# Will this change to a Trainium2 kernel pass its check?

The kernel runs 3 model parts in a row (pe, gru, lumina) on the 8 cores of one Trainium2 chip. It is written with Tile and Bass and kept as a source tree under src/, which a build step joins into one file. The check builds it, runs it in the instruction-level simulator with the race detector on, and compares the outputs with a reference. The source before the change passes.

## The change

~~~diff
--- a/src/lumina/mod.py
+++ b/src/lumina/mod.py
@@ -7,7 +7,7 @@
 def product(nc, a, t, k, s, stream, tk):
     pe = nc.tensor
     stream.need(pe, tk["cond"])
-    s.ct.up(pe.transpose(a.bank_bf(3, 12), t["lvrow"][:, :], k.ident[0:12, 0:12]))
+    s.ct.up(pe.transpose(a.bank_bf(2, 12), t["lvrow"][:, :], k.ident[0:12, 0:12]))
     s.cs.wait(pe, 1)
     for ch in range(c.K):
         stream.need(pe, tk["w_mod"][ch // 4])
@@ -16,7 +16,7 @@
     s.md.up(last)
 def silu(nc, a, t, s):
     s.ct.wait(nc.scalar, 1)
-    s.cs.up(nc.scalar.activation(t["condb"][:, :], a.bank_bf(3, 12), AF.Silu))
+    s.cs.up(nc.scalar.activation(t["condb"][:, :], a.bank_bf(2, 12), AF.Silu))
 def add_bias(nc, a, t, s, stream, tk):
     s.md.wait(nc.vector, 1)
     for n in range(3):
--- a/src/pe/back.py
+++ b/src/pe/back.py
@@ -3,10 +3,11 @@
 from src.pe import ln_m, load, mlp, proj
 def section(tc, a, t, k, ins, stream, tk):
     nc = tc.nc
-    s = sems(tc, "pb", "bb pp px ct cs md mv pj xa st ag fi fm fo ve rs hr tr h2 xm up ge dn fy y fin")
+    s = sems(tc, "pb", "vt vec bb pp px ct cs md mv pj xa st ag fi fm fo ve rs hr tr h2 xm up ge dn fy y fin")
     done = {}
     a.used.clear()
     with tc.tile_critical(name="pe_back", done=done):
+        ln_m.vectors(nc, a, t, k, s, stream, tk)
         mod.product(nc, a, t, k, s, stream, tk)
         proj.project(nc, a, t, s, "g")
         proj.project(nc, a, t, s, "e")
@@ -22,6 +23,7 @@
         for i in range(mlp.M):
             last = mlp.down_e(nc, a, t, i)
         s.dn.up(last)
+        ln_m.store_vectors(nc, a, t, s)
         mod.silu(nc, a, t, s)
         for own in "ge":
             ln_m.store(nc, a, t, s, nc.scalar, own)
--- a/src/pe/front.py
+++ b/src/pe/front.py
@@ -3,9 +3,9 @@
 from src.lumina import load as l_load
 from src.pe import attention, ln_a, load, proj, qkv
 from src.pe import config as c
-PE = "H12 T0 H2 T1 H2 X T2 H1 B T3 H1 C K0 T4 Q0 T5 k0 V0 T6 q0 V1 T7 K1 T8 Q1 T9 k1 V2 q1 V3 K2 Q2 k2 V4 q2"
-ACT = "T0 W T1 D T2 T3 C K0 T4 Q0 T5 V0 T6 V1 T7 K1 T8 Q1 T9 V2 V3 K2 Q2 V4"
-DVE = "A S0 G0 S1 N0 G1 S2 N1 W G2 X S3 N2 B G3 S4 N3 G4 S5 N4 G5 S6 N5 G6 k0 S7 N6 G7 q0 S8 N7 G8 S9 N8 G9 N9 k1 q1 k2 q2"
+PE = "H12 T0 H2 T1 H1 C T2 H1 T3 B K0 T4 Q0 T5 k0 V0 T6 q0 V1 T7 K1 T8 Q1 T9 k1 V2 q1 V3 K2 Q2 k2 V4 q2"
+ACT = "T0 D T1 W T2 C T3 B K0 T4 Q0 T5 V0 T6 V1 T7 K1 T8 Q1 T9 V2 V3 K2 Q2 V4"
+DVE = "S0 G0 S1 N0 G1 S2 N1 G2 A S3 N2 G3 W S4 N3 G4 S5 N4 G5 S6 N5 G6 S7 N6 G7 S8 N7 G8 k0 S9 N8 G9 q0 N9 k1 q1 k2 q2"
 UNIT = {"K": lambda g: 2 * g, "Q": lambda g: 2 * g + 1}
 def steps(order):
     for step in order.split():
@@ -26,8 +26,6 @@
                 ln_a.transpose(nc, a, t, k, s, i)
             elif op == "H":
                 warm(nc, a, t, i)
-            elif op == "X":
-                ln_a.vectors(nc, a, t, k, s, stream, tk)
             elif op == "B":
                 ln_a.biases(nc, a, t, s, stream, tk)
             elif op == "C":
@@ -45,6 +43,8 @@
                 ln_a.scale_weights(nc, t, s, stream, tk, nc.scalar, range(4))
             elif op == "T":
                 ln_a.evacuate(nc, a, t, s, i)
+            elif op == "B":
+                ln_a.store_biases(nc, a, t, s, stream, tk)
             elif op == "C":
                 qkv.table_copies(nc, a, t, s)
             elif op == "V":
@@ -62,10 +62,6 @@
                 ln_a.scale_weights(nc, t, s, stream, tk, nc.vector, range(4, 8))
             elif op == "A":
                 ln_a.gain(nc, t, s, stream, tk)
-            elif op == "X":
-                ln_a.store_vectors(nc, a, t, s)
-            elif op == "B":
-                ln_a.store_biases(nc, a, t, s)
             else:
                 qkv.combine(nc, a, t, s, UNIT[op.upper()](i))
         attention.programs(nc, a, t, k, s)
--- a/src/pe/ln_a.py
+++ b/src/pe/ln_a.py
@@ -4,39 +4,34 @@
 AF = mybir.ActivationFunctionType
 ALU = mybir.AluOpType
 def gain(nc, t, s, stream, tk):
-    for ticket in tk["gb"]:
-        stream.need(nc.vector, ticket)
-    s.vec.up(nc.vector.tensor_copy(t["vec"][:, 50:58], t["gb_a"][:, 0, :]))
-def vectors(nc, a, t, k, s, stream, tk):
-    for ticket in tk["vec"]:
-        stream.need(nc.tensor, ticket)
-    s.vt.up(nc.tensor.transpose(a.bank_bf(7, 64)[:, 0:50], t["vrow"][:, :], k.ident[0:50, 0:50]))
-def store_vectors(nc, a, t, s):
-    s.vt.wait(nc.vector, 1)
-    s.vec.up(nc.vector.tensor_copy(t["vec"][:, 0:50], a.bank_bf(7, 64)[:, 0:50]))
+    stream.need(nc.vector, tk["gb"][0])
+    s.vec.up(nc.vector.tensor_copy(t["gain"][:, :], t["gb_a"][:, 0, :]))
 def biases(nc, a, t, s, stream, tk):
     pe = nc.tensor
-    for ticket in tk["gb"] + tk["w"] + [tk["bv"]]:
+    for ticket in [tk["gb"][1]] + tk["w"] + [tk["bv"]]:
         stream.need(pe, ticket)
+    s.cs.wait(pe, 2)
     b_a = t["gb_a"][:, 1, :]
     for m in range(2):
         for ch in range(c.K):
-            pe.matmul(a.bank(6, 1, at=m), lhsT=t["wraw"][:, m, ch, :], rhs=b_a[:, ch : ch + 1], start=ch == 0, stop=ch == c.K - 1)
-    row = a.bank(6, 128, rows=slice(0, 1), at=64)
+            pe.matmul(a.bank(7, 1, at=m), lhsT=t["wraw"][:, m, ch, :], rhs=b_a[:, ch : ch + 1], start=ch == 0, stop=ch == c.K - 1)
+    row = a.bank(7, 128, rows=slice(0, 1), at=64)
     for ch in range(c.K):
         pe.matmul(row, lhsT=b_a[:, ch : ch + 1], rhs=t["wraw"][:, 2, ch, :], start=ch == 0, stop=False)
     s.bm.up(pe.matmul(row, lhsT=t["ones"][0:1, 0:1], rhs=t["bvraw"][:, :], start=False, stop=True))
-def store_biases(nc, a, t, s):
-    s.bm.wait(nc.vector, 1)
-    s.vec.wait(nc.vector, 2)
-    s.be.up(nc.vector.tensor_tensor(out=t["beff"][:, 0:2], in0=a.bank(6, 2), in1=t["vec"][:, 0:2], op=ALU.add))
-    s.be.up(nc.vector.tensor_copy(t["bvrow"][:, :], a.bank(6, 128, rows=slice(0, 1), at=64)))
+def store_biases(nc, a, t, s, stream, tk):
+    for ticket in tk["bqk"]:
+        stream.need(nc.scalar, ticket)
+    s.bm.wait(nc.scalar, 1)
+    for m in range(2):
+        s.be.up(nc.scalar.activation(t["beff"][:, m : m + 1], a.bank(7, 1, at=m), AF.Identity, bias=t["bqk"][:, m : m + 1]))
+    s.be.up(nc.scalar.copy(t["bvrow"][:, :], a.bank(7, 128, rows=slice(0, 1), at=64)))
 def scale_weights(nc, t, s, stream, tk, eng, chunks):
     s.vec.wait(eng, 1)
     for ticket in tk["w"]:
         stream.need(eng, ticket)
     for ch in chunks:
-        out, w, g = t["wqkv"][:, :, ch, :], t["wraw"][:, :, ch, :], t["vec"][:, 50 + ch : 51 + ch]
+        out, w, g = t["wqkv"][:, :, ch, :], t["wraw"][:, :, ch, :], t["gain"][:, ch : ch + 1]
         if eng is nc.scalar:
             s.ws.up(eng.activation(out, w, AF.Copy, scale=g))
         else:
@@ -54,12 +49,12 @@
     s.rs.up(norm.rstd(nc, t["mv"][:, i, 1:2], t["rs"][:, i : i + 1], k.mhalf[:, 0:1], c.EPS, s.ve))
 def normalize(nc, t, s, i):
     s.rs.wait(nc.vector, i + 1)
-    s.tr.wait(nc.vector, i - 1)
-    s.hr.up(norm.normalize(nc, t["hrow"][:, i % 2, :], t["x"][:, i, :], t["mv"][:, i, 0:1], t["rs"][:, i : i + 1]))
+    s.tr.wait(nc.vector, i - 2)
+    s.hr.up(norm.normalize(nc, t[f"hrow{i % 3}"][:, :], t["x"][:, i, :], t["mv"][:, i, 0:1], t["rs"][:, i : i + 1]))
 def transpose(nc, a, t, k, s, i):
     s.hr.wait(nc.tensor, i + 1)
     s.ht.wait(nc.tensor, i - 1)
-    ps, h = a.bank_bf(i % 2), t["hrow"][:, i % 2, :]
+    ps, h = a.bank_bf(i % 2), t[f"hrow{i % 3}"]
     for ch in range(c.K):
         last = nc.tensor.transpose(ps[:, 128 * ch : 128 * ch + 128], h[:, ch :: c.K], k.ident)
     s.tr.up(last)
--- a/src/pe/ln_m.py
+++ b/src/pe/ln_m.py
@@ -5,6 +5,13 @@
 AF = mybir.ActivationFunctionType
 ALU = mybir.AluOpType
 SLOT = {"g": 10, "e": 11}
+def vectors(nc, a, t, k, s, stream, tk):
+    for ticket in tk["vec"]:
+        stream.need(nc.tensor, ticket)
+    s.vt.up(nc.tensor.transpose(a.bank_bf(3, 48, at=64), t["vrow"][:, :], k.ident[0:48, 0:48]))
+def store_vectors(nc, a, t, s):
+    s.vt.wait(nc.scalar, 1)
+    s.vec.up(nc.scalar.copy(t["vec"][:, :], a.bank_bf(3, 48, at=64)))
 def mv(t, own):
     return t["mv"][0 : OWN[own], SLOT[own], :]
 def rs(t, own):
@@ -54,13 +61,14 @@
             if j % 2:
                 s.tr.up(last)
 def scale(nc, t, s, eng, ch, out, ps):
-    g, b = t["vec"][:, 2 + ch : 3 + ch], t["vec"][:, 10 + ch : 11 + ch]
+    g, b = t["vec"][:, ch : ch + 1], t["vec"][:, 8 + ch : 9 + ch]
     if eng is nc.scalar:
         s.h2.up(eng.activation(out, ps, AF.Identity, bias=b, scale=g))
     else:
         s.h2.up(eng.tensor_scalar(out, ps, g, b, ALU.mult, ALU.add))
 def store(nc, a, t, s, eng, own):
     on_act = eng is nc.scalar
+    s.vec.wait(eng, 1)
     if own == "g":
         s.tr.wait(eng, 2 if on_act else 1)
         for ch in range(5, 8) if on_act else range(5):
--- a/src/pe/load.py
+++ b/src/pe/load.py
@@ -1,7 +1,7 @@
 from concourse import bass
 from src.common import rope
 from src.pe import config as c
-VECS = (("pe_b_q", 0, 1), ("pe_b_k", 1, 1), ("pe_g_m", 2, 8), ("pe_b_m", 10, 8), ("pe_b_up", 18, 32))
+VECS = (("pe_g_m", 0, 8), ("pe_b_m", 8, 8), ("pe_b_up", 16, 32))
 BC = ("pe_ls_a", "pe_b_o", "pe_ls_m", "pe_b_down")
 def first(nc, t, ins, stream):
     k = {}
@@ -9,12 +9,12 @@
     x = ins["pe_x"].rearrange("(n p) d -> p n d", p=128)
     for i in range(c.TILES):
         k["x", i] = stream.load(sp, t["x"][:, i, :], x[:, i, :])
-        if i == 1:
+        if i == 3:
             k["w"] = [stream.load(sp, t["wraw"][:, m, :, :], ins[name].rearrange("(p j) n -> p j n", j=8)) for m, name in enumerate(("pe_w_q", "pe_w_k", "pe_w_v"))]
+    k["cs"] = [x for j, name in enumerate(("pe_cos", "pe_sin")) for x in rope.load(stream, act, ins[name], t["csrow"], j, ((0, 4), (512, 4), (1024, 2)))]
     k["gb"] = [stream.load(act, t["gb_a"][:, j, :], ins[name].rearrange("(p j) -> p j", j=8)) for j, name in enumerate(("pe_g_a", "pe_b_a"))]
-    k["cs"] = [x for j, name in enumerate(("pe_cos", "pe_sin")) for x in rope.load(stream, act, ins[name], t["csrow"], j, ((0, 4), (512, 4), (1024, 2)))]
+    k["bqk"] = [stream.load(act, t["bqk"][:, j : j + 1], ins[name].rearrange("(p o) -> p o", o=1)) for j, name in enumerate(("pe_b_q", "pe_b_k"))]
     k["bv"] = stream.load(act, t["bvraw"][:, :], ins["pe_b_v"][:].partition_broadcast(1))
-    k["vec"] = [stream.load(act, t["vrow"][row : row + n, :], ins[name].rearrange("(c p) -> c p", p=128)) for name, row, n in VECS]
     return k
 def own_rows(nc, t, ins, pid):
     g = ins["pe_x"][c.FIRST :, :].rearrange("(t s) d -> t s d", t=c.STEPS)
@@ -24,8 +24,9 @@
         nc.sync.dma_start(out=t["xo_e"][64 * n : 64 * n + 64, :], in_=ins["pe_x"][bass.ds(pid * 64, 64), 512 * n : 512 * n + 512])
 def second(nc, t, ins, stream, tk):
     k = {}
-    for ticket in tk["w"] + tk["cs"] + tk["vec"]:
+    for ticket in tk["w"] + tk["cs"] + tk["gb"] + tk["bqk"] + [tk["bv"]]:
         stream.need(nc.sync, ticket)
+    k["vec"] = [stream.load(nc.sync, t["vrow"][row : row + n, :], ins[name].rearrange("(c p) -> c p", p=128)) for name, row, n in VECS]
     k["bc"] = [stream.load(nc.sync, t["bc_g"][:, j, :], ins[name][:].partition_broadcast(128)) for j, name in enumerate(BC)]
     k["bc_e"] = []
     for n in range(2):
--- a/src/pe/mlp.py
+++ b/src/pe/mlp.py
@@ -22,7 +22,7 @@
     s.up.up(last)
 def gelu(nc, a, t, s, m):
     s.up.wait(nc.scalar, m + 1)
-    s.ge.up(nc.scalar.activation(t["hid"][:, m, :], a.bank(UP_BANKS[m % 4], 160), AF.Gelu_apprx_tanh, bias=t["vec"][:, 18 + m : 19 + m]))
+    s.ge.up(nc.scalar.activation(t["hid"][:, m, :], a.bank(UP_BANKS[m % 4], 160), AF.Gelu_apprx_tanh, bias=t["vec"][:, 16 + m : 17 + m]))
 def down_g(nc, a, t, s, stream, tk, n):
     for i, m in enumerate(ORDER):
         s.ge.wait(nc.tensor, m + 1)
--- a/src/pe/plan.py
+++ b/src/pe/plan.py
@@ -4,14 +4,18 @@
     "hT": ("A", 20480, (128, 8, 1280), BF),
     "wraw": ("A", 40960, (128, 3, 8, 128), BF),
     "wqkv": ("A", 47104, (128, 3, 8, 128), BF),
-    "hrow": ("A", 53248, (128, 2, 1024), BF),
+    "hrow0": ("A", 53248, (128, 1024), BF),
+    "hrow1": ("A", 55296, (128, 1024), BF),
+    "hrow2": ("D", 30720, (128, 1024), BF),
     "qk0": ("A", 57344, (128, 2, 1280), BF),
     "csrow": ("A", 62464, (128, 2, 10, 32), BF),
     "w_down": ("A", 0, (128, 32, 1024), BF),
     "w_up": ("B", 0, (128, 8, 4096), BF),
     "w_o": ("C", 0, (128, 8, 1024), BF),
     "csdup": ("D", 19456, (128, 2, 10, 128), BF),
-    "vec": ("D", 3136, (128, 66), F32),
+    "vec": ("D", 3136, (128, 48), F32),
+    "gain": ("D", 3328, (128, 8), F32),
+    "bqk": ("D", 3872, (128, 2), BF),
     "gb_a": ("D", 3424, (128, 2, 8), BF),
     "mv": ("D", 3456, (128, 16, 2), F32),
     "rs": ("D", 3584, (128, 16), F32),
@@ -43,7 +47,7 @@
     "xb_e": ("D", 59392, (128, 512), F32),
     "h2T": ("D", 61440, (128, 8, 160), BF),
     "ones": ("D", 64000, (128, 128), BF),
-    "vrow": ("D", 64256, (50, 128), BF),
+    "vrow": ("D", 64256, (48, 128), BF),
     "hid": ("D", 4096, (128, 32, 160), BF),
     "bb_g": ("D", 19456, (96, 1024), F32),
     "bb_e": ("D", 23552, (128, 512), F32),
--- a/src/pe/qkv.py
+++ b/src/pe/qkv.py
@@ -14,7 +14,6 @@
 BLOCKS = ((0, 4, 2, 6, 0), (512, 4, 3, 7, 0), (1024, 2, 4, 5, 0))
 def table_transposes(nc, a, t, k, s):
     s.cd.wait(nc.tensor, 4)
-    s.be.wait(nc.tensor, 2)
     for j in range(2):
         tile = 0
         for at, w, *banks in BLOCKS:
@@ -62,7 +61,7 @@
 def values(nc, a, t, s, v):
     s.ws.wait(nc.tensor, 8)
     s.ht.wait(nc.tensor, 2 * v + 2)
-    s.cs.wait(nc.tensor, 2)
+    s.be.wait(nc.tensor, 3)
     s.vv.wait(nc.tensor, v - 1)
     for i in range(2):
         ps = a.bank(6 + v % 2, 128, at=128 * i)
~~~

## Review

The diff reorders the three engine lists in src/pe/front.py and moves bias work to bank 7 and to the scalar engine. This read asks which semaphores front.py declares, how each letter maps to a call, and what H, the warm step beside the new C and B, is given.

~~~text
$ cat -n src/pe/front.py | sed -n '1,75p'
1	from src.common.sems import sems
2	from src.common.warm import warm
3	from src.lumina import load as l_load
4	from src.pe import attention, ln_a, load, proj, qkv
5	from src.pe import config as c
6	PE = "H12 T0 H2 T1 H2 X T2 H1 B T3 H1 C K0 T4 Q0 T5 k0 V0 T6 q0 V1 T7 K1 T8 Q1 T9 k1 V2 q1 V3 K2 Q2 k2 V4 q2"
7	ACT = "T0 W T1 D T2 T3 C K0 T4 Q0 T5 V0 T6 V1 T7 K1 T8 Q1 T9 V2 V3 K2 Q2 V4"
8	DVE = "A S0 G0 S1 N0 G1 S2 N1 W G2 X S3 N2 B G3 S4 N3 G4 S5 N4 G5 S6 N5 G6 k0 S7 N6 G7 q0 S8 N7 G8 S9 N8 G9 N9 k1 q1 k2 q2"
9	UNIT = {"K": lambda g: 2 * g, "Q": lambda g: 2 * g + 1}
10	def steps(order):
11	    for step in order.split():
12	        yield step[0], int(step[1:] or 0)
13	def section(tc, a, t, k, ins, stream):
14	    nc = tc.nc
15	    s = sems(tc, "pf", "vt vec bm be ws st ag ve rs hr tr ht cd ct cs pj qb rt t1 ro pv vv s mx nm nt st2 ex po ln rc nd pp wo fin")
16	    done = {}
17	    a.used.clear()
18	    with tc.tile_critical(name="pe_front", done=done):
19	        tk = load.first(nc, t, ins, stream)
20	        nc.scalar.preload_act_table_set("natural_log_exp_and_others")
21	        tk |= load.second(nc, t, ins, stream, tk)
22	        for i in range(c.TILES):
23	            ln_a.rstd(nc, t, k, s, i)
24	        for op, i in steps(PE):
25	            if op == "T":
26	                ln_a.transpose(nc, a, t, k, s, i)
27	            elif op == "H":
28	                warm(nc, a, t, i)
29	            elif op == "X":
30	                ln_a.vectors(nc, a, t, k, s, stream, tk)
31	            elif op == "B":
32	                ln_a.biases(nc, a, t, s, stream, tk)
33	            elif op == "C":
34	                qkv.table_transposes(nc, a, t, k, s)
35	            elif op == "V":
36	                qkv.values(nc, a, t, s, i)
37	            elif op in "KQ":
38	                qkv.project(nc, a, t, s, UNIT[op](i))
39	            else:
40	                qkv.rotate(nc, a, t, k, s, UNIT[op.upper()](i))
41	        for op, i in steps(ACT):
42	            if op == "D":
43	                qkv.duplicate(nc, t, s, stream, tk)
44	            elif op == "W":
45	                ln_a.scale_weights(nc, t, s, stream, tk, nc.scalar, range(4))
46	            elif op == "T":
47	                ln_a.evacuate(nc, a, t, s, i)
48	            elif op == "C":
49	                qkv.table_copies(nc, a, t, s)
50	            elif op == "V":
51	                qkv.store_values(nc, a, t, s, i)
52	            else:
53	                qkv.add_bias(nc, a, t, s, UNIT[op](i))
54	        for op, i in steps(DVE):
55	            if op == "S":
56	                ln_a.stats(nc, t, s, stream, tk, i)
57	            elif op == "G":
58	                ln_a.aggregate(nc, t, s, i)
59	            elif op == "N":
60	                ln_a.normalize(nc, t, s, i)
61	            elif op == "W":
62	                ln_a.scale_weights(nc, t, s, stream, tk, nc.vector, range(4, 8))
63	            elif op == "A":
64	                ln_a.gain(nc, t, s, stream, tk)
65	            elif op == "X":
66	                ln_a.store_vectors(nc, a, t, s)
67	            elif op == "B":
68	                ln_a.store_biases(nc, a, t, s)
69	            else:
70	                qkv.combine(nc, a, t, s, UNIT[op.upper()](i))
71	        attention.programs(nc, a, t, k, s)
72	        s.vv.wait(nc.sync, 5)
73	        s.ro.wait(nc.sync, 6)
74	        tk["w_down"] = load.down(nc, t, ins, stream, 1)
75	        tk |= l_load.modulation(nc, t, ins, stream)
~~~

front.py line 28 hands the warm step the arena a and its count, and line 34 sends C to qkv.table_transposes, which loses its be wait in the diff. This read asks which banks the table transposes, copies, projections and values use and what each waits for.

~~~text
$ cat -n src/pe/qkv.py | sed -n '1,80p'
1	from concourse import mybir
2	from src.common import rope
3	from src.pe import config as c
4	AF = mybir.ActivationFunctionType
5	ALU = mybir.AluOpType
6	def unit(m):
7	    at, n = c.GROUPS[m // 2]
8	    return (0 if m % 2 else 1), at, n, ("QT" if m % 2 else "KT")
9	def duplicate(nc, t, s, stream, tk):
10	    for ticket in tk["cs"]:
11	        stream.need(nc.scalar, ticket)
12	    for made in rope.duplicate(nc, t["csrow"], t["csdup"], c.TILES):
13	        s.cd.up(made)
14	BLOCKS = ((0, 4, 2, 6, 0), (512, 4, 3, 7, 0), (1024, 2, 4, 5, 0))
15	def table_transposes(nc, a, t, k, s):
16	    s.cd.wait(nc.tensor, 4)
17	    s.be.wait(nc.tensor, 2)
18	    for j in range(2):
19	        tile = 0
20	        for at, w, *banks in BLOCKS:
21	            for n in range(w):
22	                last = rope.transpose(nc, t["csdup"], j, tile, w, n, k.ident, a.bank(banks[j], 128 * w))
23	                tile += 1
24	        s.ct.up(last)
25	def table_copies(nc, a, t, s):
26	    for j, out in enumerate(("cosT", "sinT")):
27	        s.ct.wait(nc.scalar, j + 1)
28	        nc.scalar.copy(t[out][:, 0:1024], a.bank(BLOCKS[0][2 + j], 1024))
29	        s.cs.up(nc.scalar.copy(t[out][:, 1024:1280], a.bank(BLOCKS[2][2 + j], 256)))
30	def project(nc, a, t, s, m):
31	    col, at, n, _ = unit(m)
32	    s.ws.wait(nc.tensor, 8)
33	    s.ht.wait(nc.tensor, (at + n) // 128)
34	    s.cs.wait(nc.tensor, 2)
35	    s.qb.wait(nc.tensor, m - 1)
36	    ps = a.bank(2 + m % 2, n)
37	    for ch in range(c.K):
38	        last = nc.tensor.matmul(ps, lhsT=t["wqkv"][:, col, ch, :], rhs=t["hT"][:, ch, at : at + n], start=ch == 0, stop=ch == c.K - 1)
39	    s.pj.up(last)
40	def add_bias(nc, a, t, s, m):
41	    col, at, n, _ = unit(m)
42	    s.be.wait(nc.scalar, 2)
43	    s.pj.wait(nc.scalar, m + 1)
44	    s.qb.up(nc.scalar.activation(t["qk0"][:, col, at : at + n], a.bank(2 + m % 2, n), AF.Identity, bias=t["beff"][:, col : col + 1]))
45	def rotate(nc, a, t, k, s, m):
46	    col, at, n, _ = unit(m)
47	    s.qb.wait(nc.tensor, m + 1)
48	    s.cs.wait(nc.tensor, 2)
49	    s.t1.wait(nc.tensor, m - 1)
50	    s.rt.up(nc.tensor.matmul(a.bank(4 + m % 2, n), lhsT=k.rot, rhs=t["qk0"][:, col, at : at + n], start=True, stop=True))
51	def combine(nc, a, t, s, m):
52	    col, at, n, out = unit(m)
53	    cols = slice(at, at + n)
54	    tmp, dst = t["rope_tmp"][:, m % 2, 0:n], t[out][:, cols]
55	    s.cs.wait(nc.vector, 2)
56	    s.qb.wait(nc.vector, m + 1)
57	    nc.vector.tensor_tensor(out=dst, in0=t["qk0"][:, col, cols], in1=t["cosT"][:, cols], op=ALU.mult)
58	    s.rt.wait(nc.vector, m + 1)
59	    s.t1.up(nc.vector.tensor_tensor(out=tmp, in0=a.bank(4 + m % 2, n), in1=t["sinT"][:, cols], op=ALU.mult))
60	    s.t1.wait(nc.vector, m + 1)
61	    s.ro.up(nc.vector.tensor_tensor(out=dst, in0=dst, in1=tmp, op=ALU.add))
62	def values(nc, a, t, s, v):
63	    s.ws.wait(nc.tensor, 8)
64	    s.ht.wait(nc.tensor, 2 * v + 2)
65	    s.cs.wait(nc.tensor, 2)
66	    s.vv.wait(nc.tensor, v - 1)
67	    for i in range(2):
68	        ps = a.bank(6 + v % 2, 128, at=128 * i)
69	        for ch in range(c.K):
70	            nc.tensor.matmul(ps, lhsT=t["hT"][:, ch, 128 * (2 * v + i) : 128 * (2 * v + i) + 128], rhs=t["wqkv"][:, 2, ch, :], start=ch == 0, stop=False)
71	        last = nc.tensor.matmul(ps, lhsT=t["ones"][0:1, :], rhs=t["bvrow"][:, :], start=False, stop=True)
72	    s.pv.up(last)
73	def store_values(nc, a, t, s, v):
74	    s.pv.wait(nc.scalar, v + 1)
75	    out = t["V"][:, 2 * v : 2 * v + 2, :].rearrange("p n (x d) -> p n x d", x=3)[:, :, 0::2, :]
76	    s.vv.up(nc.scalar.copy(out, a.bank(6 + v % 2, 256).rearrange("p (n x d) -> p n x d", n=2, x=2)))
~~~

front.py lines 27 and 28 call warm with the arena, and the new PE list in the diff puts H1 after T2 and C. This search asks where warm is defined and called and where the bank helpers bank and bank_bf are defined, so that its bank can be compared with C and B.

~~~text
$ grep -rnE 'def warm|warm\(|def bank|def bank_bf|class Arena|used' src
src/pe/front.py:17:    a.used.clear()
src/pe/front.py:28:                warm(nc, a, t, i)
src/pe/back.py:8:    a.used.clear()
src/common/warm.py:1:def warm(nc, a, t, n, bank=7, times=4):
src/common/arena.py:9:    def __init__(self, used):
src/common/arena.py:11:        self.used = used
src/common/arena.py:13:        self.used.add(name)
src/common/arena.py:15:class Arena:
src/common/arena.py:22:        self.used = set()
src/common/arena.py:23:        self.t = Tensors(self.used)
src/common/arena.py:34:    def bank(self, i, cols=BANK, rows=slice(0, 128), at=0):
src/common/arena.py:37:        self.used.add(i // 2)
src/common/arena.py:39:    def bank_bf(self, i, cols=2 * BANK, rows=slice(0, 128), at=0):
src/common/arena.py:48:        names = [n for n in self.used if n not in but]
~~~

The grep placed warm at src/common/warm.py:1 with a default bank of 7, and bank at src/common/arena.py:34. qkv.py line 14 names bank 7 for sine block 512, and line 22 hands that bank to the table transposes. This read asks whether the warm step writes bank 7 and whether anything waits before it.

~~~text
$ cat -n src/common/warm.py | sed -n '1,10p'
1	def warm(nc, a, t, n, bank=7, times=4):
2	    ones = t["ones"][:, :].unsqueeze(1).broadcast_to([128, times, 128])
3	    for _ in range(n):
4	        last = nc.tensor.matmul(a.bank(bank, 128 * times).rearrange("p (n c) -> p n c", n=times), lhsT=t["ones"][:, :], rhs=ones, start=True, stop=True)
5	    return last
~~~

warm.py line 4 writes 128*times columns of bank 7, 512 with the default 4, and warm.py holds no wait. The grep placed bank at arena.py:34. This read asks how bank and bank_bf turn an index and an offset into PSUM columns, and whether the 1024-column read of qkv.py line 28 crosses from bank 6 into 7.

~~~text
$ cat -n src/common/arena.py | sed -n '1,56p'
1	from concourse import mybir
2	BF = mybir.dt.bfloat16
3	F32 = mybir.dt.float32
4	SIZE = {BF: 2, F32: 4}
5	REGIONS = {"A": (0, 65536), "B": (65536, 65536), "C": (131072, 16384), "D": (147456, 65344)}
6	TOTAL = 212800
7	BANK = 512
8	class Tensors(dict):
9	    def __init__(self, used):
10	        super().__init__()
11	        self.used = used
12	    def __getitem__(self, name):
13	        self.used.add(name)
14	        return super().__getitem__(name)
15	class Arena:
16	    def __init__(self, nc):
17	        self.nc = nc
18	        base = -(-nc.sbuf_base // 32) * 32
19	        self.slab = nc.alloc_sbuf_tensor("arena_slab", [128, TOTAL], mybir.dt.uint8)
20	        self.base = base
21	        self.pairs = [nc.alloc_psum_tensor(f"banks{2 * i}{2 * i + 1}", [128, 2 * BANK], F32) for i in range(4)]
22	        self.used = set()
23	        self.t = Tensors(self.used)
24	    def place(self, plan):
25	        for name, (region, offset, shape, dtype) in plan.items():
26	            start, room = REGIONS[region]
27	            size = SIZE[dtype]
28	            for n in shape[1:]:
29	                size *= n
30	            assert offset % 32 == 0 and offset + size <= room, (name, offset, size, room)
31	            assert name not in self.t, name
32	            self.t[name] = self.nc.alloc_sbuf_tensor_at(name, list(shape), dtype, offset=self.base + start + offset)
33	        return self.t
34	    def bank(self, i, cols=BANK, rows=slice(0, 128), at=0):
35	        start = BANK * (i % 2) + at
36	        assert start + cols <= 2 * BANK
37	        self.used.add(i // 2)
38	        return self.pairs[i // 2][rows, start : start + cols]
39	    def bank_bf(self, i, cols=2 * BANK, rows=slice(0, 128), at=0):
40	        return self.bank(i, cols // 2, rows, at // 2).bitcast(BF)
41	    def whole(self, *names):
42	        out = []
43	        for n in names:
44	            x = self.pairs[n] if isinstance(n, int) else dict.__getitem__(self.t, n)
45	            out.append(x[tuple(slice(None) for _ in x.shape)])
46	        return out
47	    def touched(self, *but):
48	        names = [n for n in self.used if n not in but]
49	        return self.whole(*sorted(names, key=str))
~~~

arena.py lines 34 to 38 make banks 6 and 7 one pair of 1024 columns, so qkv.py line 28 with j equal to 1 reads both banks whole. For the SBUF hazard, this read asks which tiles in plan.py share bytes with hrow2, gain, bqk, vec and vrow as the diff places them.

~~~text
$ cat -n src/pe/plan.py | sed -n '1,70p'
1	from src.common.arena import BF, F32
2	PLAN = {
3	    "x": ("A", 0, (128, 10, 1024), BF),
4	    "hT": ("A", 20480, (128, 8, 1280), BF),
5	    "wraw": ("A", 40960, (128, 3, 8, 128), BF),
6	    "wqkv": ("A", 47104, (128, 3, 8, 128), BF),
7	    "hrow": ("A", 53248, (128, 2, 1024), BF),
8	    "qk0": ("A", 57344, (128, 2, 1280), BF),
9	    "csrow": ("A", 62464, (128, 2, 10, 32), BF),
10	    "w_down": ("A", 0, (128, 32, 1024), BF),
11	    "w_up": ("B", 0, (128, 8, 4096), BF),
12	    "w_o": ("C", 0, (128, 8, 1024), BF),
13	    "csdup": ("D", 19456, (128, 2, 10, 128), BF),
14	    "vec": ("D", 3136, (128, 66), F32),
15	    "gb_a": ("D", 3424, (128, 2, 8), BF),
16	    "mv": ("D", 3456, (128, 16, 2), F32),
17	    "rs": ("D", 3584, (128, 16), F32),
18	    "beff": ("D", 3648, (128, 4), F32),
19	    "raw": ("D", 3680, (128, 2, 12), F32),
20	    "mx": ("D", 3776, (128, 2, 2, 3), F32),
21	    "tiny": ("D", 3840, (128, 4), F32),
22	    "cosT": ("D", 4096, (128, 1280), BF),
23	    "sinT": ("D", 6656, (128, 1280), BF),
24	    "QT": ("D", 9216, (128, 1280), BF),
25	    "KT": ("D", 11776, (128, 1280), BF),
26	    "V": ("D", 14336, (128, 10, 192), BF),
27	    "bvrow": ("D", 18176, (1, 128), BF),
28	    "bvraw": ("D", 18432, (1, 128), BF),
29	    "rope_tmp": ("D", 32768, (128, 2, 512), BF),
30	    "PT": ("D", 19456, (128, 3, 1024), BF),
31	    "nmx": ("D", 25600, (128, 10, 128), BF),
32	    "nmT": ("D", 28160, (128, 1280), BF),
33	    "rc": ("D", 30720, (128, 2, 256), F32),
34	    "send_g": ("D", 34816, (128, 8, 96), BF),
35	    "send_e": ("D", 36352, (128, 8, 64), BF),
36	    "recv_g": ("D", 37376, (128, 8, 96), BF),
37	    "recv_e": ("D", 38912, (128, 8, 64), BF),
38	    "xo_g": ("D", 39936, (96, 1024), BF),
39	    "xo_e": ("D", 41984, (128, 512), BF),
40	    "bc_g": ("D", 43008, (128, 4, 1024), BF),
41	    "bc_e": ("D", 51200, (128, 4, 512), BF),
42	    "xb_g": ("D", 55296, (96, 1024), F32),
43	    "xb_e": ("D", 59392, (128, 512), F32),
44	    "h2T": ("D", 61440, (128, 8, 160), BF),
45	    "ones": ("D", 64000, (128, 128), BF),
46	    "vrow": ("D", 64256, (50, 128), BF),
47	    "hid": ("D", 4096, (128, 32, 160), BF),
48	    "bb_g": ("D", 19456, (96, 1024), F32),
49	    "bb_e": ("D", 23552, (128, 512), F32),
50	    "h2_g": ("D", 25600, (96, 1024), BF),
51	    "h2_e": ("D", 27648, (128, 512), BF),
52	    "y_g": ("D", 28672, (96, 1024), BF),
53	    "y_e": ("D", 30720, (128, 512), BF),
54	}
~~~

The diff puts hrow2 at D 30720, where plan.py also starts rc (line 33) and y_e (line 53); gain, bqk and 48-column vec fit the gaps of lines 14 to 22. This read asks, for the banks the diff moves into in pe_back, what precedes and follows ln_m.vectors and mod.product.

~~~text
$ cat -n src/pe/back.py | sed -n '1,50p'
1	from src.common.sems import sems
2	from src.lumina import mod
3	from src.pe import ln_m, load, mlp, proj
4	def section(tc, a, t, k, ins, stream, tk):
5	    nc = tc.nc
6	    s = sems(tc, "pb", "bb pp px ct cs md mv pj xa st ag fi fm fo ve rs hr tr h2 xm up ge dn fy y fin")
7	    done = {}
8	    a.used.clear()
9	    with tc.tile_critical(name="pe_back", done=done):
10	        mod.product(nc, a, t, k, s, stream, tk)
11	        proj.project(nc, a, t, s, "g")
12	        proj.project(nc, a, t, s, "e")
13	        ln_m.transpose(nc, a, t, k, s, "g")
14	        ln_m.fold_mix(nc, a, t, k, s)
15	        ln_m.transpose(nc, a, t, k, s, "e")
16	        for m in range(mlp.M):
17	            mlp.up(nc, a, t, s, stream, tk, m)
18	        s.md.wait(nc.sync, 1)
19	        tk["w_down"] = load.down(nc, t, ins, stream, 0) + tk["w_down"]
20	        for n in range(2):
21	            mlp.down_g(nc, a, t, s, stream, tk, n)
22	        for i in range(mlp.M):
23	            last = mlp.down_e(nc, a, t, i)
24	        s.dn.up(last)
25	        mod.silu(nc, a, t, s)
26	        for own in "ge":
27	            ln_m.store(nc, a, t, s, nc.scalar, own)
28	        for m in range(mlp.M):
29	            mlp.gelu(nc, a, t, s, m)
30	        mod.add_bias(nc, a, t, s, stream, tk)
31	        for n in range(2):
32	            proj.add(nc, a, t, s, "g", n)
33	            ln_m.stats(nc, t, s, "g", n)
34	        ln_m.aggregate(nc, t, s, "g")
35	        proj.add(nc, a, t, s, "e")
36	        ln_m.stats(nc, t, s, "e")
37	        ln_m.aggregate(nc, t, s, "e")
38	        ln_m.normalize(nc, t, s, "g")
39	        ln_m.fold_out(nc, a, t, s)
40	        ln_m.store(nc, a, t, s, nc.vector, "g")
41	        ln_m.normalize(nc, t, s, "e")
42	        ln_m.store(nc, a, t, s, nc.vector, "e")
43	        for n in range(2):
44	            mlp.finish(nc, a, t, s, "g", n)
45	        s.dn.wait(nc.vector, 3)
46	        s.xm.wait(nc.vector, 2)
47	        mlp.finish(nc, a, t, s, "e")
48	        proj.prepare(nc, t, s, stream, tk)
49	        ln_m.prepare(nc, t, s)
50	        for own in "ge":
~~~

back.py runs ln_m.vectors at the head of the tensor queue and silu on the scalar queue before the stores; those lines do not show the banks of proj or ln_m. The warm step after C and T2 weighs more, so this read asks what transpose T2 and evacuate wait for and signal.

~~~text
$ cat -n src/pe/ln_a.py | sed -n '1,78p'
1	from concourse import mybir
2	from src.common import norm
3	from src.pe import config as c
4	AF = mybir.ActivationFunctionType
5	ALU = mybir.AluOpType
6	def gain(nc, t, s, stream, tk):
7	    for ticket in tk["gb"]:
8	        stream.need(nc.vector, ticket)
9	    s.vec.up(nc.vector.tensor_copy(t["vec"][:, 50:58], t["gb_a"][:, 0, :]))
10	def vectors(nc, a, t, k, s, stream, tk):
11	    for ticket in tk["vec"]:
12	        stream.need(nc.tensor, ticket)
13	    s.vt.up(nc.tensor.transpose(a.bank_bf(7, 64)[:, 0:50], t["vrow"][:, :], k.ident[0:50, 0:50]))
14	def store_vectors(nc, a, t, s):
15	    s.vt.wait(nc.vector, 1)
16	    s.vec.up(nc.vector.tensor_copy(t["vec"][:, 0:50], a.bank_bf(7, 64)[:, 0:50]))
17	def biases(nc, a, t, s, stream, tk):
18	    pe = nc.tensor
19	    for ticket in tk["gb"] + tk["w"] + [tk["bv"]]:
20	        stream.need(pe, ticket)
21	    b_a = t["gb_a"][:, 1, :]
22	    for m in range(2):
23	        for ch in range(c.K):
24	            pe.matmul(a.bank(6, 1, at=m), lhsT=t["wraw"][:, m, ch, :], rhs=b_a[:, ch : ch + 1], start=ch == 0, stop=ch == c.K - 1)
25	    row = a.bank(6, 128, rows=slice(0, 1), at=64)
26	    for ch in range(c.K):
27	        pe.matmul(row, lhsT=b_a[:, ch : ch + 1], rhs=t["wraw"][:, 2, ch, :], start=ch == 0, stop=False)
28	    s.bm.up(pe.matmul(row, lhsT=t["ones"][0:1, 0:1], rhs=t["bvraw"][:, :], start=False, stop=True))
29	def store_biases(nc, a, t, s):
30	    s.bm.wait(nc.vector, 1)
31	    s.vec.wait(nc.vector, 2)
32	    s.be.up(nc.vector.tensor_tensor(out=t["beff"][:, 0:2], in0=a.bank(6, 2), in1=t["vec"][:, 0:2], op=ALU.add))
33	    s.be.up(nc.vector.tensor_copy(t["bvrow"][:, :], a.bank(6, 128, rows=slice(0, 1), at=64)))
34	def scale_weights(nc, t, s, stream, tk, eng, chunks):
35	    s.vec.wait(eng, 1)
36	    for ticket in tk["w"]:
37	        stream.need(eng, ticket)
38	    for ch in chunks:
39	        out, w, g = t["wqkv"][:, :, ch, :], t["wraw"][:, :, ch, :], t["vec"][:, 50 + ch : 51 + ch]
40	        if eng is nc.scalar:
41	            s.ws.up(eng.activation(out, w, AF.Copy, scale=g))
42	        else:
43	            s.ws.up(eng.tensor_scalar(out, w, g, None, ALU.mult))
44	def stats(nc, t, s, stream, tk, i):
45	    stream.need(nc.vector, tk["x", i])
46	    raw = t["raw"][:, i % 2, :]
47	    for j in range(2):
48	        s.st.up(nc.vector.bn_stats(out=raw[:, 6 * j : 6 * j + 6], in_=t["x"][:, i, 512 * j : 512 * j + 512]))
49	def aggregate(nc, t, s, i):
50	    s.st.wait(nc.vector, 2 * i + 2)
51	    s.ag.up(nc.vector.bn_aggr(out=t["mv"][:, i, :], in_=t["raw"][:, i % 2, :]))
52	def rstd(nc, t, k, s, i):
53	    s.ag.wait(nc.gpsimd, i + 1)
54	    s.rs.up(norm.rstd(nc, t["mv"][:, i, 1:2], t["rs"][:, i : i + 1], k.mhalf[:, 0:1], c.EPS, s.ve))
55	def normalize(nc, t, s, i):
56	    s.rs.wait(nc.vector, i + 1)
57	    s.tr.wait(nc.vector, i - 1)
58	    s.hr.up(norm.normalize(nc, t["hrow"][:, i % 2, :], t["x"][:, i, :], t["mv"][:, i, 0:1], t["rs"][:, i : i + 1]))
59	def transpose(nc, a, t, k, s, i):
60	    s.hr.wait(nc.tensor, i + 1)
61	    s.ht.wait(nc.tensor, i - 1)
62	    ps, h = a.bank_bf(i % 2), t["hrow"][:, i % 2, :]
63	    for ch in range(c.K):
64	        last = nc.tensor.transpose(ps[:, 128 * ch : 128 * ch + 128], h[:, ch :: c.K], k.ident)
65	    s.tr.up(last)
66	def evacuate(nc, a, t, s, i):
67	    s.tr.wait(nc.scalar, i + 1)
68	    ps = a.bank_bf(i % 2).rearrange("p (c r) -> p c r", c=c.K)
69	    s.ht.up(nc.scalar.copy(t["hT"][:, :, 128 * i : 128 * i + 128], ps))
~~~

ln_a.py lines 60, 61 and 65 give T2 waits on hr 3 and ht 1 and one signal tr; ht 1 comes from scalar T0, ahead of C. Another hazard is the build: the diff passes the BF tile bqk as activation bias. This search asks whether the library checks the type of a bias.

~~~text
$ grep -rnE 'bias.*dtype|bias.*(float32|fp32)|assert.*bias' lib/concourse
(library or docs, not printed)
~~~

The lib grep pointed to act_table.py lines 9 and 105, tile_matmul.py line 1585, mx_numpy.py line 137 and pwp_rust.pyi line 31; those lines show no type check on a bias, so this stays open. This search asks which banks the pe_back products in src/pe and src/lumina use, for the moves to banks 2 and 3.

~~~text
$ grep -rnE 'a\.bank(_bf)?\(|BANKS? ?=|bias=' src
src/pe/proj.py:26:                last = nc.tensor.matmul(a.bank(n, rows=slice(0, 96)), lhsT=t["recv_g"][:, ch, :], rhs=t["w_o"][:, ch, 512 * n : 512 * n + 512], start=ch == 0, stop=ch == 7)
src/pe/proj.py:31:                last = nc.tensor.matmul(a.bank(2, rows=slice(64 * n, 64 * n + 64)), lhsT=t["recv_e"][:, ch, :], rhs=t["w_o"][:, ch, 512 * n : 512 * n + 512], start=ch == 0, stop=ch == 7)
src/pe/proj.py:38:    s.xa.up(nc.vector.tensor_tensor(out=xb, in0=a.bank(n if own == "g" else 2, rows=rows), in1=xb, op=ALU.add))
src/pe/mlp.py:7:UP_BANKS = (6, 7, 0, 1)
src/pe/mlp.py:19:    ps = a.bank(UP_BANKS[m % 4], 160)
src/pe/mlp.py:25:    s.ge.up(nc.scalar.activation(t["hid"][:, m, :], a.bank(UP_BANKS[m % 4], 160), AF.Gelu_apprx_tanh, bias=t["vec"][:, 18 + m : 19 + m]))
src/pe/mlp.py:32:        last = nc.tensor.matmul(a.bank(2 + n, rows=slice(0, 96)), lhsT=t["hid"][:, m, 0:96], rhs=t["w_down"][:, m, 512 * n : 512 * n + 512], start=i == 0, stop=i == M - 1)
src/pe/mlp.py:37:        last = nc.tensor.matmul(a.bank(6, rows=slice(64 * n, 64 * n + 64)), lhsT=t["hid"][:, m, 96:160], rhs=t["w_down"][:, m, 512 * n : 512 * n + 512], start=i == 0, stop=i == M - 1)
src/pe/mlp.py:45:    s.fy.up(nc.vector.tensor_tensor(out=tmp, in0=a.bank(2 + n if own == "g" else 6, rows=rows), in1=bc(t, own, 2)[:, cols], op=ALU.mult))
src/pe/ln_m.py:25:    s.fm.up(norm.fold_mix(nc, a.bank(3, 2), k.mix2, mv(t, "e")))
src/pe/ln_m.py:28:    s.fo.up(nc.vector.tensor_copy(mv(t, "e"), a.bank(3, 2)))
src/pe/ln_m.py:45:            ps = a.bank_bf(4 + ch // 5, 96, at=128 * (ch % 5))
src/pe/ln_m.py:53:            last = nc.tensor.transpose(a.bank_bf(3 - j // 2, 128, at=128 * (j % 2)), h[:, 128 * j : 128 * j + 128], k.ident)
src/pe/ln_m.py:59:        s.h2.up(eng.activation(out, ps, AF.Identity, bias=b, scale=g))
src/pe/ln_m.py:67:            scale(nc, t, s, eng, ch, t["h2T"][:, ch, 0:96], a.bank_bf(4 + ch // 5, 96, at=128 * (ch % 5)))
src/pe/ln_m.py:72:                scale(nc, t, s, eng, 4 * f + j, t["h2T"][:, 4 * f + j, 96:160], a.bank_bf(3 - j // 2, 64, at=128 * (j % 2) + 64 * f))
src/pe/ln_a.py:13:    s.vt.up(nc.tensor.transpose(a.bank_bf(7, 64)[:, 0:50], t["vrow"][:, :], k.ident[0:50, 0:50]))
src/pe/ln_a.py:16:    s.vec.up(nc.vector.tensor_copy(t["vec"][:, 0:50], a.bank_bf(7, 64)[:, 0:50]))
src/pe/ln_a.py:24:            pe.matmul(a.bank(6, 1, at=m), lhsT=t["wraw"][:, m, ch, :], rhs=b_a[:, ch : ch + 1], start=ch == 0, stop=ch == c.K - 1)
src/pe/ln_a.py:25:    row = a.bank(6, 128, rows=slice(0, 1), at=64)
src/pe/ln_a.py:32:    s.be.up(nc.vector.tensor_tensor(out=t["beff"][:, 0:2], in0=a.bank(6, 2), in1=t["vec"][:, 0:2], op=ALU.add))
src/pe/ln_a.py:33:    s.be.up(nc.vector.tensor_copy(t["bvrow"][:, :], a.bank(6, 128, rows=slice(0, 1), at=64)))
src/pe/ln_a.py:62:    ps, h = a.bank_bf(i % 2), t["hrow"][:, i % 2, :]
src/pe/ln_a.py:68:    ps = a.bank_bf(i % 2).rearrange("p (c r) -> p c r", c=c.K)
src/pe/attention.py:25:        last = nc.tensor.matmul(a.bank((u + h) % 3, w), lhsT=t["QT"][head(h), q], rhs=t["KT"][head(h), at : at + w], start=True, stop=True)
src/pe/attention.py:31:        s.mx.up(attend.maxima(nc, a.bank((use(p) + h) % 3, CHUNKS[p % 3][1]), t["mx"][:, i % 2, h, p % 3 : p % 3 + 1]))
src/pe/attention.py:40:    ps = a.bank_bf(u % 3, 256, rows=slice(0, 65))
src/pe/attention.py:47:    s.mx.up(nc.vector.tensor_copy(t["nmT"][0:65, BLOCKS[b] : BLOCKS[b] + Q], a.bank_bf(u % 3, 256, rows=slice(0, 65))))
src/pe/attention.py:60:            nc.tensor.matmul(a.bank(pair + h, Q, at=Q * kt), lhsT=t["KT"][head(h), keys], rhs=t["QT"][head(h), q], start=kt == 0, stop=False, skip_group_check=True)
src/pe/attention.py:64:        last = nc.tensor.matmul(a.bank(pair + h).rearrange("p (n q) -> p n q", n=2), lhsT=t["ones"][r, :], rhs=both, start=False, stop=True, skip_group_check=True)
src/pe/attention.py:69:    s.ex.up(nc.scalar.activation(t["PT"][:, n % 3, :], a.bank(4 + 2 * (n % 2), 1024), AF.Exp, scale=c.SCALE))
src/pe/attention.py:78:            last = nc.tensor.matmul(a.bank(3, Q, at=Q * h), lhsT=t["V"][:, j, 64 * h : 64 * h + 128], rhs=t["PT"][:, n % 3, 512 * h + Q * kt : 512 * h + Q * kt + Q],
src/pe/attention.py:86:        s.ln.up(attend.log_sums(nc, a.bank(3, Q, rows=head(1 - h), at=Q * h), rc[head(h)]))
src/pe/attention.py:93:        ps, rc = a.bank(3, Q, rows=head(h), at=Q * h), t["rc"][head(h), b % 2, :]
src/pe/qkv.py:22:                last = rope.transpose(nc, t["csdup"], j, tile, w, n, k.ident, a.bank(banks[j], 128 * w))
src/pe/qkv.py:28:        nc.scalar.copy(t[out][:, 0:1024], a.bank(BLOCKS[0][2 + j], 1024))
src/pe/qkv.py:29:        s.cs.up(nc.scalar.copy(t[out][:, 1024:1280], a.bank(BLOCKS[2][2 + j], 256)))
src/pe/qkv.py:36:    ps = a.bank(2 + m % 2, n)
src/pe/qkv.py:44:    s.qb.up(nc.scalar.activation(t["qk0"][:, col, at : at + n], a.bank(2 + m % 2, n), AF.Identity, bias=t["beff"][:, col : col + 1]))
src/pe/qkv.py:50:    s.rt.up(nc.tensor.matmul(a.bank(4 + m % 2, n), lhsT=k.rot, rhs=t["qk0"][:, col, at : at + n], start=True, stop=True))
(90 lines in all)
~~~

The grep shows pe_back writing bank 2 at proj.py line 31 and bank 3 at ln_m.py lines 25 and 53; 50 of 90 lines stayed unprinted. qkv.py line 22 hands the bank to rope.transpose. This search asks how rope.transpose is defined.

~~~text
$ grep -rnE 'def |bitcast|matmul|transpose|need|return|yield' src/common/rope.py
3:def load(stream, queue, source, csrow, j, blocks):
9:    return tickets
10:def duplicate(nc, csrow, out, n):
16:    return made
17:def transpose(nc, dup, j, tile, w, n, ident, ps):
18:    return nc.tensor.matmul(ps[:, n :: w] if w > 1 else ps, lhsT=dup[:, j, tile, :], rhs=ident, start=True, stop=True, skip_group_check=True)
~~~

rope.py line 18 writes the bank by a tensor matmul, so all four 512-block tiles fill bank 7 for j equal to 1. The build hazard of the BF bias bqk is still open. This search asks which lines of the Bass source handle the bias of an activation and whether one refuses bfloat16.

~~~text
$ grep -rnE bias lib/concourse/bass.py
(nothing)
~~~

The search of lib/concourse/bass.py printed no line about a bias, so whether a bfloat16 bias is refused was not shown and stays open. On the lines read, the warm step after C and T2 overwrites the sine block in bank 7 unguarded. This asks whether the check reports a race there.

## Verdict

1. The diff moves C ahead of T2 on the tensor queue and leaves one H1 after T2. qkv.py line 14 and rope.py line 18 write sine block 512 into all 512 columns of bank 7. warm.py lines 1 to 4 write the same 512 columns without a wait.
2. Before, front.py line 6 ran every H before C, so nothing warm followed the table transposes.
3. Now H1 follows T2. T2 waits for hr 3 and ht 1 (ln_a.py lines 60, 61); ht 1 comes from scalar T0. The reader is the scalar copy of qkv.py line 28, 1024 columns over banks 6 and 7 (arena.py lines 34 to 38). It stands in scalar C, after scalar T2, which needs the tr of tensor T2. Nothing makes H1 wait for cs, so write and read are unordered: this fires.
4. The new B waits for cs 2, so biases are safe, but that wait stands after H1. values waits for be 3, which covers bank 7 after B.
5. hrow2 shares D 30720 with rc and y_e; the ordering of rc was not read and stays open. The gaps for gain, bqk and vec hold.
6. In pe_back, scalar store_vectors precedes silu, and product waits for cs 1 before later writes of banks 2 and 3. The product's own output banks, the stream tickets and the bfloat16 bias stay open, weighed as less likely.

Forecast: data race.

## The check

~~~text
tile_stack_pe_gru_lumina.py: 40 modules, 1514 lines
E   concourse.bass_interp.WorkerRaceCondition: Worker process crashed during simulation: 1 (exit code 1), 2 (exit code 1), 3 (exit code 1), 4 (exit code 1), 5 (exit code 1), 6 (exit code 1), 7 (exit code 1), 8 (exit code 1)
E   Worker 1 raised bass_rust.PsumBankConflict: PSUM bank conflict (core 0): Activation READ(banks67) and the earlier PE WRITE(banks67) both use PSUM bank 7, partitions 0-31, and nothing orders them: the earlier instruction is PE instruction #60 and engine Activation is only synchronized with PE instructions through #59. Two engines may not access one 2048-byte PSUM bank within the same 32-partition quadrant at the same time, reads included and whether or not their bytes overlap (here partitions 0-127 on PE and 0-127 on Activation): the bank is one single-ported RAM per partition and the hardware does not arbitrate. On trn2 the NEFF runs to completion and NRT reports TRAINIUM_NC_ERROR_TYPE_PSUM_COLLISION (NRT_EXEC_COMPLETED_WITH_ERR, code 1004), a colliding read can return corrupted data and a colliding Activation or DVE write is mostly dropped; measured for every pairing of a PE write, an Activation read or write and a DVE read or write in one block, clean across quadrants and across banks. Order the two with a semaphore wait, or put them on different banks. (neuron-cc's scheduler f
E   Prior Instruction I-361 :  PE Matmult out=[dt.float32@banks67_set+512:[[1024, 128], [1, 512]]] in=[dt.bfloat16@timed_kernel/ones_154_set:[[128, 128], [0, 4], [1, 128]], dt.bfloat16@timed_kernel/ones_154_set:[[128, 128], [1, 128]]] start_tensor_calc=True stop_tensor_calc=True tile_size=(128, 128) tile_position=(0, 0)  layer=timed_kernel
E   Current Instruction I-649 : ACT TensorCopy wait:S[pf_ct]>=2 out=[dt.bfloat16@timed_kernel/sinT_132_set:[[1280, 128], [1, 1024]]] in=[dt.float32@banks67_set:[[1024, 128], [1, 1024]]]  layer=timed_kernel
E   Prior WRITE AP: PhysicalAccessPattern(ap=[[1024, 128], [1, 512]], offset=512, dtype=dt.float32, dynamic_ap_info=None, memref='banks67', memsetref='banks67_set', shape_register=None, bass_ap=None)
E   Current READ AP: PhysicalAccessPattern(ap=[[1024, 128], [1, 1024]], offset=0, dtype=dt.float32, dynamic_ap_info=None, memref='banks67', memsetref='banks67_set', shape_register=None, bass_ap=None)
E   Prior Instruction Traceback:
E     File "test_sim_stack_pe_gru_lumina.py", line 1161, in test_tile_stack_pe_gru_lumina
E       _rtest()
E     File "test_sim_stack_pe_gru_lumina.py", line 867, in test_tile_stack_pe_gru_lumina
E       _ret = tile_stack_pe_gru_lumina_kernel(tc, ins, outs)
E     File "src/main.py:8, in tile_stack_pe_gru_lumina_kernel
E       schedule__run(tc, ins, outs)
E     File "src/schedule.py:32, in schedule__run
E       tk = pe_front__section(tc, a, t, k, ins, stream)
E     File "src/pe/front.py:28, in pe_front__section
E       common_warm__warm(nc, a, t, i)
E     File "src/common/warm.py:4, in common_warm__warm
E       last = nc.tensor.matmul(a.bank(bank, 128 * times).rearrange("p (n c) -> p n c", n=times), lhsT=t["ones"][:, :], rhs=ones, start=True, stop=True)
E   Current Instruction Traceback:
E     File "test_sim_stack_pe_gru_lumina.py", line 1161, in test_tile_stack_pe_gru_lumina
E       _rtest()
E     File "test_sim_stack_pe_gru_lumina.py", line 867, in test_tile_stack_pe_gru_lumina
E       _ret = tile_stack_pe_gru_lumina_kernel(tc, ins, outs)
E     File "src/main.py:8, in tile_stack_pe_gru_lumina_kernel
E       schedule__run(tc, ins, outs)
E     File "src/schedule.py:32, in schedule__run
E       tk = pe_front__section(tc, a, t, k, ins, stream)
E     File "src/pe/front.py:49, in pe_front__section
E       pe_qkv__table_copies(nc, a, t, s)
E     File "src/pe/qkv.py:27, in pe_qkv__table_copies
E       nc.scalar.copy(t[out][:, 0:1024], a.bank(pe_qkv__BLOCKS[0][2 + j], 1024))
E   (The other workers' errors are in this exception's `raised`, and on stderr.)
1 failed
~~~

## Finding the cause

The run confirmed the unordered pair: the tensor matmul of warm.py line 4 and the scalar copy of qkv.py line 27 of the changed tree, both on bank 7. This patch moves that warm step ahead of C in the PE list and asks whether the check then passes, with the bfloat16 bias and the hrow2 order still open.

The message names a scalar read of banks67 in table_copies, waiting for pf_ct 2, and an earlier tensor write of 512 columns of bank 7 by warm.py line 4. The change set the PE list of src/pe/front.py line 6 to hold "H1 C T2 H1 T3 B", so one warm step runs after C has filled bank 7 with the sine block of 512 and before B, whose wait for cs 2 is the first guard. The wait for ct 2 covers the table transposes and not the later warm matmul, and T2 waits only for hr 3 and ht 1. The warm matmul can overwrite the sine block before or while the scalar copy reads it. Before the change, each warm step of the list stood ahead of C.

~~~diff
--- a/src/pe/front.py
+++ b/src/pe/front.py
@@ -3,7 +3,7 @@
 from src.lumina import load as l_load
 from src.pe import attention, ln_a, load, proj, qkv
 from src.pe import config as c
-PE = "H12 T0 H2 T1 H1 C T2 H1 T3 B K0 T4 Q0 T5 k0 V0 T6 q0 V1 T7 K1 T8 Q1 T9 k1 V2 q1 V3 K2 Q2 k2 V4 q2"
+PE = "H12 T0 H2 T1 H2 C T2 T3 B K0 T4 Q0 T5 k0 V0 T6 q0 V1 T7 K1 T8 Q1 T9 k1 V2 q1 V3 K2 Q2 k2 V4 q2"
 ACT = "T0 D T1 W T2 C T3 B K0 T4 Q0 T5 V0 T6 V1 T7 K1 T8 Q1 T9 V2 V3 K2 Q2 V4"
 DVE = "S0 G0 S1 N0 G1 S2 N1 G2 A S3 N2 G3 W S4 N3 G4 S5 N4 G5 S6 N5 G6 S7 N6 G7 S8 N7 G8 k0 S9 N8 G9 q0 N9 k1 q1 k2 q2"
 UNIT = {"K": lambda g: 2 * g, "Q": lambda g: 2 * g + 1}
~~~

The collision on bank 7 between the warm matmul and the sine copy should be gone, since ct 2 then follows each warm step in tensor order. The check will likely pass; the bfloat16 bias and the hrow2 sharing were not settled by lines read.

~~~text
tile_stack_pe_gru_lumina.py: 40 modules, 1514 lines
Relative error of output 0 in the simulator: 3.135e-03
Relative error of output 1 in the simulator: 4.352e-03
Relative error of output 2 in the simulator: 4.836e-03
1 passed
~~~

## Why

In src/pe/front.py the changed PE list placed one warm step (H1) after C and T2. C fills bank 7 with a sine block through qkv.table_transposes, and src/common/warm.py line 4 writes all 512 columns of bank 7 with no wait. The scalar copy into sinT in qkv.table_copies waits for ct 2, which the last sine table transpose signals, so that wait does not cover a later warm matmul. The first run failed on that pair with PsumBankConflict. Moving only that warm step ahead of C, with the rest of the change kept, passed, which isolates its place in the list as the cause.

In the source before the change and in the version that passed, every warm step stood ahead of C; the list with one between C and B failed.

Read before the verdict: src/pe/front.py:1-75, src/pe/qkv.py:1-80, src/common/warm.py:1-10, src/common/arena.py:1-56, src/pe/plan.py:1-70, src/pe/back.py:1-50, src/pe/ln_a.py:1-78.
